# Will this change to a Trainium2 kernel pass its check?

The kernel runs 3 model parts in a row (ditxl, bertb, codegen350) on the 8 cores of one Trainium2 chip. It is written with Tile and Bass and kept as a source tree under src/, which a build step joins into one file. The check builds it, runs it in the instruction-level simulator with the race detector on, and compares the outputs with a reference. The source before the change passes.

## The change

~~~diff
--- a/src/bertb/layer.py
+++ b/src/bertb/layer.py
@@ -10,7 +10,6 @@
 DVE = "S0 S1 S2 T0 S3 T1 S4 T2 S5 T3 X0 T4 T5 X1"
 def run(c):
     loads.vectors(c)
-    loads.following(c)
     qkv.values_sp(c)
     loads.late(c)
     codegen.run(c)
@@ -30,8 +29,9 @@
     proj.pe(c)
     mlp.up_pe(c)
     mlp.down_pe(c)
+    prep.keys_pe(c, range(6))
     mlp.columns_pe(c)
-    prep.keys_pe(c, range(prep.FILLS))
+    prep.keys_pe(c, range(6, prep.FILLS))
     warm(c, 6, c.a["ck"][:, 0, :, :].rearrange("p h f -> p (h f)"), bank=6)
     preload(c, AF.Exp)
     for m in range(6):
--- a/src/bertb/loads.py
+++ b/src/bertb/loads.py
@@ -3,8 +3,8 @@
 from src.bertb.config import MY_T
 from src.bertb.plan import VECTORS
 from src.ditxl.loads import LOADS as BEFORE
-PARTS = {"up": 6, "q": 2, "k": 2, "v": 2, "o": 2, "next_up": 2, "next_down": 2, "down": 6}
-NAMES = [n for w in ("up", "q", "k", "v", "o", *VECTORS, "next_up", "next_down", "down") for n in (names(w, PARTS[w]) if w in PARTS else [w])]
+PARTS = {"up": 6, "q": 2, "k": 2, "v": 2, "o": 2, "down": 6}
+NAMES = [n for w in ("up", "q", "k", "v", "o", *VECTORS, "down") for n in (names(w, PARTS[w]) if w in PARTS else [w])]
 AT = {n: BEFORE + i for i, n in enumerate(NAMES)}
 LOADS = BEFORE + len(NAMES)
 KEYS = dict(zip(VECTORS, ("b_v", "b_o", "g_a", "b_a", "b_down", "g_m", "b_m")))
@@ -20,9 +20,6 @@
 def vectors(c):
     for n in VECTORS:
         issue(c, AT[n], c.a[n][:], c.x[f"bertb_{KEYS[n]}"][:].partition_broadcast(MY_T))
-def following(c):
-    for n in ("up", "down"):
-        issue_parts(c, AT, f"next_{n}", PARTS[f"next_{n}"], c.a[f"cw_{n}"][:], c.x[f"codegen350_w_{n}"][:, :].rearrange("(k p) c -> p k c", p=128))
 def late(c):
     c.sp.wait_ge(c.s.rx_k, PER_SEND)
     issue_parts(c, AT, "down", PARTS["down"], c.a["bw_down"][:], c.x["bertb_w_down"][:, :].rearrange("(k p) c -> p k c", p=128))
--- a/src/codegen350/attn.py
+++ b/src/codegen350/attn.py
@@ -65,7 +65,7 @@
 def back_pe(c):
     a, pe, s = c.a, c.pe, c.s
     pe.wait_ge(s.cs_dve, 4)
-    pe.wait_ge(s.cj_act, 1)
+    pe.wait_ge(s.cj_act, 2)
     for i in range(4):
         last = pe.transpose(back(c)[:, i, :], a["cp"][:, i].rearrange("p j b -> p (j b)"), a["id_b"][0:GROUPS, 0:GROUPS])
     last.then_inc(s.cv_pe, 1)
--- a/src/codegen350/layer.py
+++ b/src/codegen350/layer.py
@@ -17,12 +17,13 @@
     attn.values_pe(c)
     mlp.heads_pe(c)
     mlp.sum_pe(c)
+    qkv.rows(c, range(5, 8), True)
     qkv.act(c)
     mlp.up_act(c)
     preload(c, AF.Exp)
     attn.softmax_act(c)
     mlp.act(c)
-    qkv.rows_dve(c)
+    qkv.rows(c, range(5), False)
     qkv.dve(c)
     attn.softmax_dve(c)
     attn.values_dve(c)
--- a/src/codegen350/loads.py
+++ b/src/codegen350/loads.py
@@ -1,9 +1,9 @@
 from src.bertb.mlp import y_all
 from src.common.exchange import PER_SEND, PER_SHARED
-from src.common.stream import issue
+from src.common.stream import issue, issue_parts, names
 from src.bertb.loads import LOADS as BEFORE
 from src.codegen350.config import B, I, J
-NAMES = ["cos", "sin", "wq", "wk", "wv", "k0", "k1", "k2", "k3", "bd", "o0", "o1", "v0", "v1", "v2", "v3"]
+NAMES = ["cos", "sin", "wq", "wk", "wv", "k0", "k1", "k2", "k3", *names("up", 2), *names("down", 2), "bd", "o0", "o1", "v0", "v1", "v2", "v3"]
 AT = {n: BEFORE + i for i, n in enumerate(NAMES)}
 LOADS = BEFORE + len(NAMES)
 def cache(c, name, out, past):
@@ -18,6 +18,8 @@
     for i, n in enumerate("qkv"):
         issue(c, AT[f"w{n}"], a["cw"][:, i, :, :], x[f"codegen350_w_{n}"][:, :].rearrange("(k p) c -> p k c", p=128))
     cache(c, "k", a["ck"], x["codegen350_k_past"])
+    for n in ("up", "down"):
+        issue_parts(c, AT, n, 2, a[f"cw_{n}"][:], x[f"codegen350_w_{n}"][:, :].rearrange("(k p) c -> p k c", p=128))
     issue(c, AT["bd"], a["cbd"][:], x["codegen350_b_down"][:].partition_broadcast(B))
 def late(c):
     c.sp.wait_ge(c.s.bd_pe, 1)
--- a/src/codegen350/mlp.py
+++ b/src/codegen350/mlp.py
@@ -1,9 +1,8 @@
 from concourse import mybir
 from src.common import exchange
 from src.common.blocks import by_tiles
-from src.common.stream import landed
+from src.common.stream import landed, names
 from src.codegen350.config import B, COL_UP, D, HM, KT
-from src.bertb.loads import parts
 from src.codegen350.loads import AT
 AF, ALU = mybir.ActivationFunctionType, mybir.AluOpType
 WIDE = 512
@@ -11,8 +10,8 @@
 def at(n):
     return slice(WIDE * n, WIDE * n + WIDE)
 def up_pe(c):
-    for i in parts("next_up"):
-        c.pe.wait_ge(*landed(c, i))
+    for n in names("up", 2):
+        c.pe.wait_ge(*landed(c, AT[n]))
     c.pe.wait_ge(c.s.cj_dve, 1)
     outs = [c.a.bank(7)[:, B * m : B * m + B] for m in range(HM)]
     by_tiles(c.nc, outs, lambda m, k: c.a["cw_up"][:, k, 128 * m : 128 * m + 128], lambda m, k: c.a["chT"][:, k, :], KT).then_inc(c.s.cu_pe, 1)
@@ -29,8 +28,8 @@
         last = c.pool.tensor_tensor(c.a["cx"][:, lo:hi], c.a["crows"][:, src : src + hi - lo], c.a["cbd"][:, lo:hi], ALU.add)
     last.then_inc(c.s.cx_pool, 1)
 def down_pe(c):
-    for i in parts("next_down"):
-        c.pe.wait_ge(*landed(c, i))
+    for n in names("down", 2):
+        c.pe.wait_ge(*landed(c, AT[n]))
     c.pe.wait_ge(c.s.cu_act, 1)
     for n in (0, 1):
         for m in range(HM):
@@ -62,7 +61,7 @@
     v.tensor_copy(a["cslice"][:], a.bank(6)[0:B, 0:128]).then_inc(s.cd_dve, 1)
     v.wait_ge(s.cx_pool, 1)
     v.wait_ge(s.rx_sum, exchange.PER_SEND)
-    v.tensor_tensor(a["cy"][:], a["call"][:].rearrange("p r f -> p (r f)"), a["cx"][:], ALU.add).then_inc(s.cd_dve, 1)
+    result(c, v, 0)
 def send_parts(c):
     c.pool.wait_ge(c.s.cd_dve, 1)
     c.pool.wait_ge(c.s.cd_act, 1)
@@ -70,4 +69,9 @@
 def send_slice(c):
     c.pool.wait_ge(c.s.cd_dve, 2)
     exchange.gather(c, c.a["call"][:], c.a["cslice"][:], c.s.rx_sum)
+    c.pool.wait_ge(c.s.rx_sum, exchange.PER_SEND)
+    result(c, c.pool, 1)
+def result(c, engine, n):
+    total = c.a["call"][:].rearrange("p r f -> p (r f)")[:, at(n)]
+    engine.tensor_tensor(c.a["cy"][:, at(n)], total, c.a["cx"][:, at(n)], ALU.add)
 
--- a/src/codegen350/qkv.py
+++ b/src/codegen350/qkv.py
@@ -3,24 +3,30 @@
 from src.common.stream import landed
 from src.codegen350.config import B, COL_B, COL_G, HALF, J, KT, SCALE, XT
 from src.codegen350.loads import AT
-ALU = mybir.AluOpType
+ALU, AF = mybir.AluOpType, mybir.ActivationFunctionType
 def heads(ps):
     return ps[:, 0 : 2 * B].rearrange("p (h b) -> p h b", h=2)
 def by_block(ap):
     return ap.rearrange("p (j i) -> p j i", j=J)
-def rows_dve(c):
-    c.dve.wait_ge(c.s.rx_x3, PER_SEND)
-    for k in range(KT):
+def rows(c, ks, on_act):
+    engine = c.act if on_act else c.dve
+    engine.wait_ge(c.s.rx_x3, PER_SEND)
+    for k in ks:
         at = HALF * (k % XT)
         g, b = (c.a["cols"][:, col + k : col + k + 1] for col in (COL_G, COL_B))
-        last = c.dve.tensor_scalar(c.a["chT"][:, k, :].rearrange("p (r t) -> p r t", r=2), c.a["bxT3_all"][:, 6:8, at : at + HALF], g, b, op0=ALU.mult, op1=ALU.add)
-    last.then_inc(c.s.cj_dve, 1)
+        out, src = c.a["chT"][:, k, :].rearrange("p (r t) -> p r t", r=2), c.a["bxT3_all"][:, 6:8, at : at + HALF]
+        if on_act:
+            last = c.act.activation(out, src, AF.Identity, bias=b, scale=g)
+        else:
+            last = c.dve.tensor_scalar(out, src, g, b, op0=ALU.mult, op1=ALU.add)
+    last.then_inc(c.s.cj_act if on_act else c.s.cj_dve, 1)
 def pe(c):
     a, pe = c.a, c.pe
     pe.wait_ge(*landed(c, AT["wv"]))
     pe.wait_ge(c.s.ct_pool, 2)
     pe.wait_ge(c.s.ct_dve, 1)
     pe.wait_ge(c.s.cj_dve, 1)
+    pe.wait_ge(c.s.cj_act, 1)
     q, kn, vn = heads(a.bank(0)), a.bank(5)[:, 0:B], a.bank(6)[:, 0:B]
     for k in range(KT):
         for out, w, opens in (
--- a/src/ditxl/layer.py
+++ b/src/ditxl/layer.py
@@ -39,6 +39,7 @@
     mod.first_pe(c)
     mod.pack_pe(c)
     ln1.columns_pe(c)
+    qkv.warm_pe(c)
     steps(c, ATTN_PE, {"Q": qkv.pair_pe, "V": qkv.value_pe, "S": attn.scores_pe, "T": attn.turn_pe, "M": mod.second_pe, "X": attn.mix_pe})
     warm(c, 8, c.a["dw_qkv"][:, 0, :, :].rearrange("p w e -> p (w e)"))
     gates.pe(c, (6, 7, 0))
--- a/src/ditxl/qkv.py
+++ b/src/ditxl/qkv.py
@@ -1,4 +1,5 @@
 from concourse import mybir
+from src.common.blocks import warm
 from src.common.stream import landed
 from src.ditxl.config import CHUNK, COL_K, E, KT, MY_E, SCALE
 from src.ditxl.loads import AT
@@ -6,6 +7,11 @@
 PAIRS = (6, 4, 6, 6)
 def ones(c):
     c.pool.memset(c.a["dv"][:, :, :, E : E + 1], 1.0).then_inc(c.s.q_pool, 1)
+def warm_pe(c):
+    c.pe.wait_ge(c.s.m_dve, 3)
+    for n in ("wq", "wk", "wv"):
+        c.pe.wait_ge(*landed(c, AT[n]))
+    warm(c, 8, c.a["dw_qkv"][:, 0, :, :].rearrange("p w e -> p (w e)"))
 def pair_pe(c, n):
     h, which = divmod(n, 2)
     if n == 0:
~~~

## Review

The diff splits qkv.rows between the Activation engine and DVE, raises the wait in back_pe to cj_act 2, and adds a cj_act wait in qkv.pe. This look asks where cj_act, cj_dve, cx_pool, rx_sum, cd_dve, cd_act, rx_x3 and the tiles chT, cy and call occur in src/.

~~~text
$ grep -rnE 'cj_act|cj_dve|cx_pool|rx_sum|cd_dve|cd_act|rx_x3|"chT"|"cy"|"call"|"cx"' src
src/schedule.py:26:    nc.sync.dma_start(out=outs[2][:, :], in_=a["cy"][:])
src/bertb/mlp.py:65:    exchange.gather(c, a["bxT3_all"][:], a["bxT3"][:], s.rx_x3)
src/bertb/mlp.py:66:    g.wait_ge(s.rx_x3, exchange.PER_SEND)
src/codegen350/mlp.py:16:    c.pe.wait_ge(c.s.cj_dve, 1)
src/codegen350/mlp.py:18:    by_tiles(c.nc, outs, lambda m, k: c.a["cw_up"][:, k, 128 * m : 128 * m + 128], lambda m, k: c.a["chT"][:, k, :], KT).then_inc(c.s.cu_pe, 1)
src/codegen350/mlp.py:29:        last = c.pool.tensor_tensor(c.a["cx"][:, lo:hi], c.a["crows"][:, src : src + hi - lo], c.a["cbd"][:, lo:hi], ALU.add)
src/codegen350/mlp.py:30:    last.then_inc(c.s.cx_pool, 1)
src/codegen350/mlp.py:56:    c.act.copy(*half(c, 1)).then_inc(c.s.cd_act, 1)
src/codegen350/mlp.py:60:    v.tensor_copy(*half(c, 0)).then_inc(s.cd_dve, 1)
src/codegen350/mlp.py:62:    v.tensor_copy(a["cslice"][:], a.bank(6)[0:B, 0:128]).then_inc(s.cd_dve, 1)
src/codegen350/mlp.py:63:    v.wait_ge(s.cx_pool, 1)
src/codegen350/mlp.py:64:    v.wait_ge(s.rx_sum, exchange.PER_SEND)
src/codegen350/mlp.py:65:    v.tensor_tensor(a["cy"][:], a["call"][:].rearrange("p r f -> p (r f)"), a["cx"][:], ALU.add).then_inc(s.cd_dve, 1)
src/codegen350/mlp.py:67:    c.pool.wait_ge(c.s.cd_dve, 1)
src/codegen350/mlp.py:68:    c.pool.wait_ge(c.s.cd_act, 1)
src/codegen350/mlp.py:71:    c.pool.wait_ge(c.s.cd_dve, 2)
src/codegen350/mlp.py:72:    exchange.gather(c, c.a["call"][:], c.a["cslice"][:], c.s.rx_sum)
src/codegen350/attn.py:18:    pe.wait_ge(c.s.cj_dve, 2)
src/codegen350/attn.py:23:    pe.wait_ge(c.s.cj_dve, 3)
src/codegen350/attn.py:68:    pe.wait_ge(s.cj_act, 1)
src/codegen350/plan.py:11:        ("chT", (128, KT, B), BF), 
src/codegen350/plan.py:16:        ("crecv", (B, 8, 128), BF), ("cslice", (B, 128), F32), ("call", (B, 8, 128), F32), 
src/codegen350/plan.py:17:        ("cx", (B, D), F32), ("cy", (B, D), BF),
src/codegen350/loads.py:24:    c.sp.wait_ge(c.s.rx_x3, PER_SEND)
src/codegen350/qkv.py:12:    c.dve.wait_ge(c.s.rx_x3, PER_SEND)
src/codegen350/qkv.py:16:        last = c.dve.tensor_scalar(c.a["chT"][:, k, :].rearrange("p (r t) -> p r t", r=2), c.a["bxT3_all"][:, 6:8, at : at + HALF], g, b, op0=ALU.mult, op1=ALU.add)
src/codegen350/qkv.py:17:    last.then_inc(c.s.cj_dve, 1)
src/codegen350/qkv.py:23:    pe.wait_ge(c.s.cj_dve, 1)
src/codegen350/qkv.py:32:            last = pe.matmul(out, w, a["chT"][:, k, :], start=opens and k == 0, stop=k == KT - 1, skip_group_check=True)
src/codegen350/qkv.py:42:    last.then_inc(c.s.cj_dve, 1)
src/codegen350/qkv.py:47:    last.then_inc(c.s.cj_dve, 1)
src/codegen350/qkv.py:50:    c.act.copy(c.a["cvn"][:], c.a.bank(6)[:, 0:B]).then_inc(c.s.cj_act, 1)
~~~

The grep listed every place: cj_act gets one increment at qkv.py:50, cy is read at schedule.py:26, and no listed wait asks for cd_dve 3. Starting from the diff's hunks in src/codegen350/mlp.py, this look asks what order now stands around up_pe, the cx writes, send_slice and the write of cy.

~~~text
$ cat -n src/codegen350/mlp.py | sed -n '1,74p'
1	from concourse import mybir
2	from src.common import exchange
3	from src.common.blocks import by_tiles
4	from src.common.stream import landed
5	from src.codegen350.config import B, COL_UP, D, HM, KT
6	from src.bertb.loads import parts
7	from src.codegen350.loads import AT
8	AF, ALU = mybir.ActivationFunctionType, mybir.AluOpType
9	WIDE = 512
10	PARTS = (2, 3)
11	def at(n):
12	    return slice(WIDE * n, WIDE * n + WIDE)
13	def up_pe(c):
14	    for i in parts("next_up"):
15	        c.pe.wait_ge(*landed(c, i))
16	    c.pe.wait_ge(c.s.cj_dve, 1)
17	    outs = [c.a.bank(7)[:, B * m : B * m + B] for m in range(HM)]
18	    by_tiles(c.nc, outs, lambda m, k: c.a["cw_up"][:, k, 128 * m : 128 * m + 128], lambda m, k: c.a["chT"][:, k, :], KT).then_inc(c.s.cu_pe, 1)
19	def up_act(c):
20	    c.act.wait_ge(c.s.cu_pe, 1)
21	    for m in range(HM):
22	        bias = c.a["cols"][:, COL_UP + m : COL_UP + m + 1]
23	        last = c.act.activation(c.a["chidT"][:, m, :], c.a.bank(7)[:, B * m : B * m + B], AF.Gelu_apprx_tanh, bias=bias)
24	    last.then_inc(c.s.cu_act, 1)
25	def rows_pool(c):
26	    c.pool.wait_ge(c.s.cx_in, 16)
27	    c.pool.wait_ge(*landed(c, AT["bd"]))
28	    for lo, hi, src in ((0, 768, 0), (768, 1024, 0)):
29	        last = c.pool.tensor_tensor(c.a["cx"][:, lo:hi], c.a["crows"][:, src : src + hi - lo], c.a["cbd"][:, lo:hi], ALU.add)
30	    last.then_inc(c.s.cx_pool, 1)
31	def down_pe(c):
32	    for i in parts("next_down"):
33	        c.pe.wait_ge(*landed(c, i))
34	    c.pe.wait_ge(c.s.cu_act, 1)
35	    for n in (0, 1):
36	        for m in range(HM):
37	            c.pe.matmul(c.a.bank(PARTS[n])[0:B, :], c.a["chidT"][:, m, :], c.a["cw_down"][:, m, at(n)], start=m == 0, stop=False)
38	def heads_pe(c):
39	    for n in ("o0", "o1"):
40	        c.pe.wait_ge(*landed(c, AT[n]))
41	    c.pe.wait_ge(c.s.cv_dve, 3)
42	    for n in (0, 1):
43	        for h in (0, 1):
44	            last = c.pe.matmul(c.a.bank(PARTS[n])[0:B, :], c.a["cmixT"][:, h, :], c.a["cw_o"][:, h, at(n)], start=False, stop=h == 1)
45	        last.then_inc(c.s.cd_pe, 1)
46	def sum_pe(c):
47	    c.pe.wait_ge(c.s.rx_part, exchange.PER_SEND)
48	    ps = c.a.bank(6)[0:B, 0:128]
49	    for r in range(8):
50	        last = c.pe.matmul(ps, c.a["id_b"][0:B, 0:B], c.a["crecv"][:, r, :], start=r == 0, stop=r == 7)
51	    last.then_inc(c.s.cd_pe, 1)
52	def half(c, n):
53	    return c.a["cpart"][:, 4 * n : 4 * n + 4, :].rearrange("p s f -> p (s f)"), c.a.bank(PARTS[n])[0:B, :]
54	def act(c):
55	    c.act.wait_ge(c.s.cd_pe, 2)
56	    c.act.copy(*half(c, 1)).then_inc(c.s.cd_act, 1)
57	def dve(c):
58	    a, v, s = c.a, c.dve, c.s
59	    v.wait_ge(s.cd_pe, 1)
60	    v.tensor_copy(*half(c, 0)).then_inc(s.cd_dve, 1)
61	    v.wait_ge(s.cd_pe, 3)
62	    v.tensor_copy(a["cslice"][:], a.bank(6)[0:B, 0:128]).then_inc(s.cd_dve, 1)
63	    v.wait_ge(s.cx_pool, 1)
64	    v.wait_ge(s.rx_sum, exchange.PER_SEND)
65	    v.tensor_tensor(a["cy"][:], a["call"][:].rearrange("p r f -> p (r f)"), a["cx"][:], ALU.add).then_inc(s.cd_dve, 1)
66	def send_parts(c):
67	    c.pool.wait_ge(c.s.cd_dve, 1)
68	    c.pool.wait_ge(c.s.cd_act, 1)
69	    exchange.all_to_all(c, c.a["crecv"][:], c.a["cpart"][:], c.s.rx_part)
70	def send_slice(c):
71	    c.pool.wait_ge(c.s.cd_dve, 2)
72	    exchange.gather(c, c.a["call"][:], c.a["cslice"][:], c.s.rx_sum)
~~~

Those lines showed rows_pool writing cx on Pool, the DVE waiting for cx_pool 1 before cy, and up_pe waiting for cj_dve but not for cj_act. From the diff's hunk in src/codegen350/layer.py, this look asks whether qkv.pe, with its new cj_act wait, precedes up_pe, and which steps precede qkv.rows on the Activation engine and send_slice on Pool.

~~~text
$ cat -n src/codegen350/layer.py | sed -n '1,50p'
1	from concourse import mybir
2	from src.codegen350 import attn, loads, mlp, qkv
3	from src.common.blocks import preload
4	AF = mybir.ActivationFunctionType
5	SENDS = 17
6	def run(c):
7	    loads.rows(c)
8	    mlp.send_parts(c)
9	    mlp.rows_pool(c)
10	    mlp.send_slice(c)
11	    c.pool.wait_ge(c.s.tx, SENDS * c.pool.remote_dma_broadcast_local_sem_inc)
12	    qkv.pe(c)
13	    mlp.up_pe(c)
14	    attn.scores_pe(c)
15	    mlp.down_pe(c)
16	    attn.back_pe(c)
17	    attn.values_pe(c)
18	    mlp.heads_pe(c)
19	    mlp.sum_pe(c)
20	    qkv.act(c)
21	    mlp.up_act(c)
22	    preload(c, AF.Exp)
23	    attn.softmax_act(c)
24	    mlp.act(c)
25	    qkv.rows_dve(c)
26	    qkv.dve(c)
27	    attn.softmax_dve(c)
28	    attn.values_dve(c)
29	    mlp.dve(c)
~~~

The layer showed qkv.pe ahead of up_pe on PE, qkv.act opening the Activation steps, and rows_pool ahead of send_slice on Pool. Open hazards: the reader of cy against two engines, the DMA queue order of the loads, and missing waits. The first grep pointed to src/schedule.py:26: what orders that read of cy after both halves?

~~~text
$ cat -n src/schedule.py | sed -n '1,60p'
1	from src.bertb import layer as bertb
2	from src.bertb.plan import PLAN as BERTB
3	from src.codegen350 import layer as codegen350
4	from src.codegen350.plan import PLAN as CODEGEN350
5	from src.common import consts
6	from src.common.arena import Arena
7	from src.common.exchange import PER_SHARED
8	from src.common.order import Ctx, section
9	from src.ditxl import layer as ditxl
10	from src.ditxl.plan import PLAN as DITXL
11	def program(tc, ins, outs):
12	    nc = tc.nc
13	    a = Arena(nc, [consts.PLAN, DITXL, BERTB, CODEGEN350])
14	    c = Ctx(tc, a, ins)
15	    with section(c, "ditxl"):
16	        ditxl.run(c)
17	    late = [(c.s.rx_y, PER_SHARED, "dy_dram"), (c.s.rx_y1, PER_SHARED, "by_dram")]
18	    with section(c, "bertb", late=late):
19	        bertb.run(c)
20	    y, by_owner = outs[0], a.made["dy_dram"][:, :].rearrange("(r h i) d -> h r i d", r=8, h=2)
21	    for half, lo in ((0, 384), (1, 0)):
22	        nc.sync.dma_start(out=y[lo : lo + 384, :].rearrange("(r i) d -> r i d", i=48), in_=by_owner[half])
23	    with section(c, "codegen350"):
24	        codegen350.run(c)
25	    nc.sync.dma_start(out=outs[1][:, :], in_=a.made["by_dram"][:, :])
26	    nc.sync.dma_start(out=outs[2][:, :], in_=a["cy"][:])
~~~

schedule.py showed the DMA that reads cy standing after the codegen350 section with no wait written at line 26. schedule.py:8 imports Ctx and section from src/common/order.py. This look asks how a section separates its instructions from what follows, and which edges it gives between engines and the Tile-ordered DMA.

~~~text
$ cat -n src/common/order.py | sed -n '1,75p'
1	from contextlib import contextmanager
2	def steps(c, order, table):
3	    for step in order.split():
4	        f = table[step[0]]
5	        f(c, int(step[1:])) if step[1:] else f(c)
6	@contextmanager
7	def section(c, name, late=()):
8	    done = {}
9	    c.a.used.clear()
10	    with c.tc.tile_critical(name=name, done=done):
11	        yield
12	        for n, engine in (("pe", c.pe), ("act", c.act), ("dve", c.dve), ("pool", c.pool)):
13	            engine.drain().then_inc(getattr(c.s, f"end_{name}_{n}"), 1)
14	        late = {n: (sem, count) for sem, count, n in late}
15	        used = [t[:] for n, t in c.a.used.items() if n not in late] + [c.a.psum[:]]
16	        for n in ("pe", "act", "dve", "pool"):
17	            done[getattr(c.s, f"end_{name}_{n}"), 1] = used
18	        for n, key in late.items():
19	            done[key] = [c.a.made[n][:]]
20	class Sems:
21	    def __init__(self, tc):
22	        self.__dict__["tc"] = tc
23	    def __getattr__(self, name):
24	        self.__dict__[name] = self.tc.alloc_semaphore(f"k_{name}", fresh=name.startswith("rx"))
25	        return self.__dict__[name]
26	class Ctx:
27	    def __init__(self, tc, arena, ins):
28	        self.tc, self.nc, self.a, self.x = tc, tc.nc, arena, ins
29	        self.pe, self.act, self.dve, self.pool, self.sp = tc.nc.tensor, tc.nc.scalar, tc.nc.vector, tc.nc.gpsimd, tc.nc.sync
30	        self.s = Sems(tc)
31	        self.ring = [getattr(self.s, f"load{i}") for i in range(24)]
~~~

order.py:13-17 showed that each section ends with drains on PE, Activation, DVE and Pool, signalling the tiles used, so the DMA of cy follows both engines. From the diff's hunk in src/bertb/layer.py, this look asks where codegen.run and prep.keys_pe stand, and what stands ahead of qkv.rows on the Activation engine and DVE.

~~~text
$ cat -n src/bertb/layer.py | sed -n '1,70p'
1	from concourse import mybir
2	from src.common.blocks import preload, warm
3	from src.common.order import steps
4	from src.bertb import attn, loads, mlp, proj, qkv
5	from src.codegen350 import loads as codegen, prep
6	from src.ditxl import mlp as ditxl
7	AF = mybir.ActivationFunctionType
8	SENDS = 15
9	PE = "S0 S1 S2 S3 T0 S4 T1 S5 T2 X0 T3 T4 T5 X1"
10	DVE = "S0 S1 S2 T0 S3 T1 S4 T2 S5 T3 X0 T4 T5 X1"
11	def run(c):
12	    loads.vectors(c)
13	    loads.following(c)
14	    qkv.values_sp(c)
15	    loads.late(c)
16	    codegen.run(c)
17	    codegen.late(c)
18	    qkv.pool(c)
19	    ditxl.y_send(c)
20	    qkv.residual(c)
21	    proj.pool(c)
22	    prep.turn(c, c.pool, 0, c.s.ct_pool)
23	    prep.twice(c)
24	    mlp.pool(c)
25	    c.pool.wait_ge(c.s.tx, SENDS * c.pool.remote_dma_broadcast_local_sem_inc)
26	    prep.clear(c)
27	    qkv.pe(c)
28	    warm(c, 8, c.a["bw_qkv"][:, 0, 0, 0:512])
29	    steps(c, PE, {"S": attn.scores_pe, "T": attn.turn_pe, "X": attn.mix_pe})
30	    proj.pe(c)
31	    mlp.up_pe(c)
32	    mlp.down_pe(c)
33	    mlp.columns_pe(c)
34	    prep.keys_pe(c, range(prep.FILLS))
35	    warm(c, 6, c.a["ck"][:, 0, :, :].rearrange("p h f -> p (h f)"), bank=6)
36	    preload(c, AF.Exp)
37	    for m in range(6):
38	        attn.exp_act(c, m)
39	    preload(c, AF.Gelu_apprx_tanh)
40	    mlp.up_act(c)
41	    prep.keys_out(c, (0, 1, 2, 3, 4, 5, 6, 8, 10))
42	    qkv.dve(c)
43	    steps(c, DVE, {"S": attn.max_dve, "T": attn.turn_dve, "X": attn.mix_dve})
44	    proj.dve(c)
45	    mlp.up_dve(c)
46	    prep.turn(c, c.dve, 1, c.s.ct_dve)
47	    mlp.dve(c)
48	    prep.keys_out(c, prep.ON_DVE)
~~~

bertb/layer.py showed keys_pe after columns_pe today, codegen.run on the load queue after loads.late, and DVE keys_out after mlp.dve. Moving six fills ahead of columns_pe opens a bank-sharing and a deadlock hazard. From the import at layer.py:5, this look asks which banks fills 0 to 5 take and what they wait for.

~~~text
$ cat -n src/codegen350/prep.py | sed -n '1,75p'
1	from concourse import mybir
2	from src.common.blocks import transposes
3	from src.common.stream import landed
4	from src.codegen350.config import I, J, TURNED
5	from src.codegen350.loads import AT
6	ALU = mybir.AluOpType
7	FILLS = TURNED // 8
8	BANKS = (1, 2, 3, 4)
9	ON_DVE = (7, 9, 11)
10	def turn(c, engine, which, sem):
11	    a = c.a
12	    for n in ("cos", "sin", "wk" if which else "wq"):
13	        engine.wait_ge(*landed(c, AT[n]))
14	    engine.wait_ge(c.s.bu_pe, 3)
15	    w = a["cw"][:, which].rearrange("p k (h e) -> p (k h) e", h=2)[:, :, 0:32].rearrange("p n (i two) -> p n i two", two=2)
16	    even, odd = w[:, :, :, 0], w[:, :, :, 1]
17	    cos, sin = (a[t][:].unsqueeze(1).to_broadcast([128, 16, 16]) for t in ("ccos", "csin"))
18	    t = a["crot"][:, :, 16 * which : 16 * which + 16]
19	    for i, (x, y) in enumerate(((even, cos), (odd, sin), (odd, cos), (even, sin))):
20	        engine.tensor_tensor(t[:, i], x, y, ALU.mult)
21	    engine.drain()
22	    engine.tensor_tensor(even, t[:, 0], t[:, 1], ALU.subtract)
23	    engine.tensor_tensor(odd, t[:, 2], t[:, 3], ALU.add).then_inc(sem, 1)
24	def twice(c):
25	    c.pool.drain()
26	    for h in (0, 1):
27	        for s in (0, 1):
28	            last = c.pool.tensor_copy(c.a["cwq2"][:, h, :, 64 * s : 64 * s + 64], c.a["cw"][:, 0, :, 64 * h : 64 * h + 64])
29	    last.then_inc(c.s.ct_pool, 1)
30	def clear(c):
31	    for t in ("cqb", "cpb", "cprod"):
32	        last = c.pool.memset(c.a[t][:], 0.0)
33	    last.then_inc(c.s.ct_pool, 1)
34	def done_with(c, n):
35	    return (c.s.ck_dve, ON_DVE.index(n) + 1) if n in ON_DVE else (c.s.ck_act, n + 1 - sum(m < n for m in ON_DVE))
36	def keys_pe(c, fills):
37	    for n in fills:
38	        if n == 0:
39	            for j in range(J):
40	                c.pe.wait_ge(*landed(c, AT[f"k{j}"]))
41	            c.pe.wait_ge(c.s.bu_act, 3)
42	        if n >= 4:
43	            c.pe.wait_ge(*done_with(c, n - 4))
44	        units = [divmod(u, 2) for u in range(8 * n, 8 * n + 8)]
45	        ins = [c.a["ck"][:, g % I, g // I, 128 * pair : 128 * pair + 128] for g, pair in units]
46	        transposes(c.nc, c.a.bank16(BANKS[n % 4]), ins, c.a["id_b"]).then_inc(c.s.ck_pe, 1)
47	def keys_out(c, fills):
48	    for n in fills:
49	        on_dve = n in ON_DVE
50	        (c.dve if on_dve else c.act).wait_ge(c.s.ck_pe, n + 1)
51	        out = c.a["ckT"][:, 8 * n : 8 * n + 8, :].rearrange("p g s -> p (g s)")
52	        (c.dve.tensor_copy if on_dve else c.act.copy)(out, c.a.bank16(BANKS[n % 4])).then_inc(c.s.ck_dve if on_dve else c.s.ck_act, 1)
~~~

prep.py:8, 35-46 and 52 showed fills writing banks 1 to 4 after loads k0 to k3 and bu_act 3, fills 4 and 5 also waiting for the Activation engine's copies. bertb/layer.py:31-33 and 40-47 point to bertb/mlp.py: which banks do up_pe, down_pe and columns_pe hold, and when are they read?

~~~text
$ cat -n src/bertb/mlp.py | sed -n '1,80p'
1	from concourse import mybir
2	from src.common import exchange, norms
3	from src.common.arena import BF
4	from src.common.blocks import by_tiles, transposes
5	from src.common.stream import landed
6	from src.bertb import proj
7	from src.bertb.config import D, EPS, HM, KT, MY_T, T
8	from src.bertb.loads import AT, parts
9	ALU, AF = mybir.AluOpType, mybir.ActivationFunctionType
10	WIDE = 8 * MY_T
11	OUT = ((6, slice(0, MY_T)), (7, slice(64, 64 + MY_T)))
12	def up_pe(c):
13	    for i in parts("up"):
14	        c.pe.wait_ge(*landed(c, i))
15	    c.pe.wait_ge(c.s.bp_dve, 5)
16	    for i in range(3):
17	        outs = [c.a.bank(3 + i)[:, MY_T * m : MY_T * m + MY_T] for m in range(8)]
18	        w = lambda m, k: c.a["bw_up"][:, k, 128 * (8 * i + m) : 128 * (8 * i + m) + 128]
19	        by_tiles(c.nc, outs, w, lambda m, k: c.a["bx1T"][:, MY_T * k : MY_T * k + MY_T], KT).then_inc(c.s.bu_pe, 1)
20	def up_dve(c):
21	    for i in range(3):
22	        c.dve.wait_ge(c.s.bu_pe, i + 1)
23	        bias = c.a["cols2"][:, 8 * i : 8 * i + 8].unsqueeze(2).to_broadcast([128, 8, MY_T])
24	        ps = c.a.bank(3 + i)[:, 0:WIDE]
25	        c.dve.tensor_tensor(ps.rearrange("p (m t) -> p m t", m=8), ps.rearrange("p (m t) -> p m t", m=8), bias, ALU.add).then_inc(c.s.bu_dve, 1)
26	def up_act(c):
27	    for i in range(3):
28	        c.act.wait_ge(c.s.bu_dve, i + 1)
29	        c.act.activation(c.a["bhidT"][:, WIDE * i : WIDE * i + WIDE], c.a.bank(3 + i)[:, 0:WIDE], AF.Gelu_apprx_tanh).then_inc(c.s.bu_act, 1)
30	def down_pe(c):
31	    for i in parts("down"):
32	        c.pe.wait_ge(*landed(c, i))
33	    c.pe.wait_ge(c.s.bu_act, 3)
34	    lhsTs = [c.a["bhidT"][:, MY_T * m : MY_T * m + MY_T] for m in range(HM)]
35	    proj.two_chunks(c, lhsTs, [c.a["bw_down"][:, m, :] for m in range(HM)], OUT).then_inc(c.s.bd_pe, 1)
36	def columns_pe(c):
37	    c.pe.wait_ge(c.s.bd_dve, 4)
38	    ins = [c.a["bxn"][:, 128 * k : 128 * k + 128] for k in range(KT)]
39	    transposes(c.nc, c.a.bank16(0)[:, 0 : KT * MY_T], ins, c.a["id_b"]).then_inc(c.s.bd_pe, 1)
40	def dve(c):
41	    a, s, v = c.a, c.s, c.dve
42	    v.wait_ge(s.bd_pe, 1)
43	    v.wait_ge(s.b_pool, 4)
44	    proj.add_rows(c, OUT, s.bd_dve, 1)
45	    for n in ("bgm", "bbm"):
46	        v.wait_ge(*landed(c, AT[n]))
47	    v.drain()
48	    v.scalar_tensor_tensor(a["bt"][:], a["bx1"][:], a["bmv"][:, 0:1], a["bgm"][:], op0=ALU.subtract, op1=ALU.mult)
49	    v.wait_ge(s.b_pool, 5)
50	    v.drain()
51	    v.scalar_tensor_tensor(a["by"][:], a["bt"][:], a["brstd"][:], a["bbm"][:], op0=ALU.mult, op1=ALU.add).then_inc(s.bd_dve, 1)
52	    v.drain()
53	    norms.stats(c.nc, a["by"][:], 256, a["bst"][:], a["bmv"][:], again=(0,)).then_inc(s.bd_dve, 1)
54	    v.wait_ge(s.b_pool, 6)
55	    norms.shift_scale(c.nc, a["bxn"][:], a["by"][:], a["bmv"][:, 0:1], a["brstd"][:]).then_inc(s.bd_dve, 1)
56	    v.wait_ge(s.bd_pe, 2)
57	    v.tensor_copy(a["bxT3"][:], a.bank16(0)[:, 0 : KT * MY_T]).then_inc(s.bd_dve, 1)
58	def pool(c):
59	    a, s, g = c.a, c.s, c.pool
60	    g.wait_ge(s.bd_dve, 1)
61	    norms.rstd(c, a["brstd"][:], a["bmv"][:, 1:2], EPS).then_inc(s.b_pool, 1)
62	    g.wait_ge(s.bd_dve, 3)
63	    norms.rstd(c, a["brstd"][:], a["bmv"][:, 1:2], EPS).then_inc(s.b_pool, 1)
64	    g.wait_ge(s.bd_dve, 5)
65	    exchange.gather(c, a["bxT3_all"][:], a["bxT3"][:], s.rx_x3)
66	    g.wait_ge(s.rx_x3, exchange.PER_SEND)
67	    exchange.gather_rows(c, y_all(c)[:, :], a["by"][:], s.rx_y1)
68	def y_all(c):
69	    return c.a.dram("by_dram", (T, D), BF)
~~~

bertb/mlp.py:11, 17, 29, 33, 35 and 39 showed banks 3 to 5 read before bu_act 3, down_pe in 6 and 7, and columns_pe in 0. Its drains at 47, 50 and 52 and Pool's in prep.py open a new hazard: result reads cx on Pool behind rows_pool. Does any drain stand in exchange.gather, and how do issue and landed count?

~~~text
$ grep -rnE 'drain\(|def (gather|all_to_all|issue|issue_parts|landed|names|send|broadcast)\(|ring|remote_dma|COL_G|"cols"|cw_up|cw_down|trigger' src/common
src/common/stream.py:1:def landed(c, i):
src/common/stream.py:2:    return c.ring[i % len(c.ring)], 16 * (i // len(c.ring) + 1)
src/common/stream.py:3:def issue(c, i, out, src):
src/common/stream.py:4:    r = len(c.ring)
src/common/stream.py:6:        c.sp.wait_ge(c.ring[i % r], 16 * (i // r))
src/common/stream.py:7:    c.sp.dma_start(out=out, in_=src).then_inc(c.ring[i % r], 16)
src/common/stream.py:8:def names(name, n):
src/common/stream.py:10:def issue_parts(c, at, name, n, out, src):
src/common/order.py:13:            engine.drain().then_inc(getattr(c.s, f"end_{name}_{n}"), 1)
src/common/order.py:31:        self.ring = [getattr(self.s, f"load{i}") for i in range(24)]
src/common/consts.py:8:        ("cols", (128, 128), F32),
src/common/consts.py:20:    g.drain()
src/common/consts.py:24:    g.drain()
src/common/consts.py:30:    g.drain()
src/common/exchange.py:3:def send(c, out, src, rx, **how):
src/common/exchange.py:4:    return c.pool.remote_dma_broadcast_einops(out, src, rx, c.s.tx, **how)
src/common/exchange.py:5:def gather(c, out, src, rx):
src/common/exchange.py:7:def all_to_all(c, out, src, rx):
src/common/norms.py:7:    nc.vector.drain()
src/common/norms.py:11:    c.pool.drain()
~~~

The lines showed no drain in src/common/exchange.py, and stream.py:2-7 showed issue waiting for the previous turn of its ring slot. From Pool's write of cx at mlp.py:29 and its unguarded read in result, this look asks what the documentation says about two dependent instructions on one engine and about drain.

~~~text
$ grep -rnE '[Ss]ame[- ]engine|\bdrain\b.*(write|read|race|pipeline|order|RAW|retire)|race detector' docs
(library or docs, not printed)
~~~

The docs answered in part: the same-engine page for Pool is docs/trainium-docs/engines/04-gpsimd-engine.md, whose line 145 speaks of the race detector and of an unwaited pair; the vector page holds separate rules. This look asks which Pool pairs that page counts, and whether waits or other Pool instructions between write and read of cx would order them.

~~~text
$ cat -n docs/trainium-docs/engines/04-gpsimd-engine.md | sed -n '118,180p'
(library or docs, not printed)
~~~

Lines 133-145 of that page, on raw Bass, name one hazard: a Pool instruction whose input partitions were written by another Q7 core, one Pool instruction earlier. They say that the simulator's race detector reports that pair when no wait stands between; elementwise pairs on equal partitions were left undecided. Following cx from mlp.py:29, this look asks whether the libraries' own text says how the race detector treats same-engine pairs, Pool and drain.

~~~text
$ grep -rnE '([Rr]ace.?[Dd]etect|detect_race|RaceDet|happens.before).*([Pp]ool|[Gg]p[Ss]imd|engine|drain|order)|([Ss]ame.engine|drain).*(race|RAW|hazard|complet|retire|in flight|pipelin)|(Pool|GpSimd|gpsimd).*(race|in flight|RAW|overlap)' lib/concourse
(library or docs, not printed)
~~~

The library lines did not show the detector's rule for same-engine pairs, so that rule stays open, as do the bank and m_dve order of qkv.warm_pe and the order of cols on the Activation engine. Between Pool's write and read of cx stand the waits for cd_dve 2 and rx_sum, but no wait for cx_pool and, in the read lines, no drain. Which result does the check give for that pair?

## Verdict

1. cy is now written half by DVE, half by Pool. Its DMA (schedule.py:26) follows the drains of order.py:13-17: closed.
2. Heaviest risk: rows_pool writes cx[0:768] and cx[768:1024] on Pool (mlp.py:28-30) and increments cx_pool. Before, DVE read cx after cx_pool 1 (mlp.py:63-65). Now Pool's result reads cx[512:1024] after waiting for cd_dve 2 and rx_sum. DVE makes its second cd_dve increment (line 62) before its cx_pool wait (line 63), so that count does not order cx; send_slice follows rows_pool at layer.py:9-10 with no drain, and the grep of src/common showed none in exchange.py. The Pool page warns, for raw Bass, of a Pool instruction whose input partitions were written by another Q7 core, one Pool instruction earlier, and says that the race detector reports that pair when no wait stands between; prep.py:21 and 25 drain in like places. Whether equal partitions exempt this pair was not shown; a data race is likely.
3. Fills 0 to 5 use banks 1 to 4 after bu_act 3 (prep.py:8, 41). up_act has then read banks 3 to 5; down_pe holds 6 and 7, columns_pe 0. Fills 4 and 5 wait for Activation copies, not DVE. Earlier users of banks 1 and 2 were not read: open, likely ordered.
4. up_pe follows qkv.pe on PE, which waits for cj_act 1; back_pe's count of 2 covers qkv.act.
5. The ring waits in stream.py:6 likely cover the renumbered loads. qkv.warm_pe's bank and m_dve count, and cols on Activation, remain open.

Forecast: data race.

## The check

~~~text
tile_stack_ditxl_bertb_codegen350.py: 37 modules, 1655 lines
E   concourse.bass_interp.WorkerRaceCondition: Worker process crashed during simulation: 3 (exit code 1), 4 (exit code 1), 5 (exit code 1), 6 (exit code 1), 7 (exit code 1), 8 (exit code 1)
E   Worker 3 raised bass_rust.RaceCondition: Single-core race (core 2)
E   READ(timed_kernel/cx_2573) without proper synchronization with prior op WRITE(timed_kernel/cx_2573) which is Pool instruction #79, but this READ is only synchronized with Pool instructions through #78.
E   Prior Instruction I-2574 :  PL TensorTensor wait:S[k_load10]>=64 out=[dt.float32@timed_kernel/cx_2573_set:[[1024, 96], [1, 768]]] in=[dt.bfloat16@timed_kernel/crows_2564_set:[[768, 96], [1, 768]], dt.bfloat16@timed_kernel/cbd_1722_set:[[1024, 96], [1, 768]]] op=AluOpType.add  layer=timed_kernel
E   Current Instruction I-2582 :  PL TensorTensor wait:S[k_rx_sum]>=16 out=[dt.bfloat16@timed_kernel/cy_2581_set+512:[[1024, 96], [1, 512]]] in=[dt.float32@timed_kernel/call_2577_set+512:[[1024, 96], [1, 512]], dt.float32@timed_kernel/cx_2573_set+512:[[1024, 96], [1, 512]]] op=AluOpType.add  layer=timed_kernel
E   Prior WRITE AP: PhysicalAccessPattern(ap=[[1024, 96], [1, 768]], offset=0, dtype=dt.float32, dynamic_ap_info=None, memref='timed_kernel/cx_2573', memsetref='timed_kernel/cx_2573_set', shape_register=None, bass_ap=None)
E   Current READ AP: PhysicalAccessPattern(ap=[[1024, 96], [1, 512]], offset=512, dtype=dt.float32, dynamic_ap_info=None, memref='timed_kernel/cx_2573', memsetref='timed_kernel/cx_2573_set', shape_register=None, bass_ap=None)
E   Shadow view of prior WRITE:2456
E   Shadow view of current READ:2469
E   Prior Instruction Traceback:
E     File "test_sim_stack_ditxl_bertb_codegen350.py", line 1161, in test_tile_stack_ditxl_bertb_codegen350
E       _rtest()
E     File "test_sim_stack_ditxl_bertb_codegen350.py", line 867, in test_tile_stack_ditxl_bertb_codegen350
E       _ret = tile_stack_ditxl_bertb_codegen350_kernel(tc, ins, outs)
E     File "src/main.py:7, in tile_stack_ditxl_bertb_codegen350_kernel
E       schedule__program(tc, ins, outs)
E     File "src/schedule.py:24, in schedule__program
E       codegen350_layer__run(c)
E     File "src/codegen350/layer.py:9, in codegen350_layer__run
E       codegen350_mlp__rows_pool(c)
E     File "src/codegen350/mlp.py:28, in codegen350_mlp__rows_pool
E       last = c.pool.tensor_tensor(c.a["cx"][:, lo:hi], c.a["crows"][:, src : src + hi - lo], c.a["cbd"][:, lo:hi], codegen350_mlp__ALU.add)
E   Current Instruction Traceback:
E     File "test_sim_stack_ditxl_bertb_codegen350.py", line 1161, in test_tile_stack_ditxl_bertb_codegen350
E       _rtest()
E     File "test_sim_stack_ditxl_bertb_codegen350.py", line 867, in test_tile_stack_ditxl_bertb_codegen350
E       _ret = tile_stack_ditxl_bertb_codegen350_kernel(tc, ins, outs)
E     File "src/main.py:7, in tile_stack_ditxl_bertb_codegen350_kernel
E       schedule__program(tc, ins, outs)
E     File "src/schedule.py:24, in schedule__program
E       codegen350_layer__run(c)
E     File "src/codegen350/layer.py:10, in codegen350_layer__run
E       codegen350_mlp__send_slice(c)
E     File "src/codegen350/mlp.py:73, in codegen350_mlp__send_slice
E       codegen350_mlp__result(c, c.pool, 1)
E     File "src/codegen350/mlp.py:76, in codegen350_mlp__result
E       engine.tensor_tensor(c.a["cy"][:, codegen350_mlp__at(n)], total, c.a["cx"][:, codegen350_mlp__at(n)], codegen350_mlp__ALU.add)
E   caused by RuntimeError: in instruction I-2582: OpDebugInfo(OpDebugInfoData { op_name: None, tensorizer_id: None, filename: Some("tile_stack_ditxl_bertb_codegen350.py"), lineno: Some(1056), bass_funcname: Some("codegen350_mlp__result"), kernel_name: Some("test_tile_stack_ditxl_bertb_codegen350:timed_kernel"), 
E   (The other workers' errors are in this exception's `raised`, and on stderr.)
1 failed
~~~

## Finding the cause

The check answered that the Pool pair on cx is reported: instruction #79 writes cx[0:768], and result reads cx[512:1024] while synchronized only through #78. This patch makes Pool wait for cx_pool 1 ahead of result. Does the check then pass, and does it report anything from the hazards still open in qkv.warm_pe or qkv.rows?

The message is a single-core RaceCondition on cx between two Pool instructions: the write of cx[0:768] by rows_pool (mlp.py:28) and the read of cx[512:1024] by result (mlp.py:76), called from send_slice (mlp.py:73). The reader is synchronized only through Pool instruction #78, while the write is #79. Issue order on Pool did not synchronize the read with the write, and the waits between them, cd_dve 2 and rx_sum, do not carry it. Before the change DVE read cx, and its wait for cx_pool 1 covered both additions of rows_pool, the last of which makes that increment. The change moved columns 512 to 1023 to Pool by the added call result(c, c.pool, 1), without that wait.

~~~diff
--- a/src/codegen350/mlp.py
+++ b/src/codegen350/mlp.py
@@ -70,6 +70,7 @@
     c.pool.wait_ge(c.s.cd_dve, 2)
     exchange.gather(c, c.a["call"][:], c.a["cslice"][:], c.s.rx_sum)
     c.pool.wait_ge(c.s.rx_sum, exchange.PER_SEND)
+    c.pool.wait_ge(c.s.cx_pool, 1)
     result(c, c.pool, 1)
 def result(c, engine, n):
     total = c.a["call"][:].rearrange("p r f -> p (r f)")[:, at(n)]
~~~

The race on cx is likely gone, since Pool now waits for the increment made by the last addition of rows_pool, which stands earlier on Pool and so cannot block it. The check likely passes; the bank of qkv.warm_pe and cols on the Activation engine remain unread risks.

~~~text
tile_stack_ditxl_bertb_codegen350.py: 37 modules, 1656 lines
Relative error of output 0 in the simulator: 2.482e-03
Relative error of output 1 in the simulator: 4.500e-03
Relative error of output 2 in the simulator: 6.049e-03
1 passed
~~~

## Why

In src/codegen350/mlp.py, rows_pool writes cx on Pool and increments cx_pool with its last addition. The change moved columns 512 to 1023 of cy from DVE to Pool, through result called in send_slice, but the wait for cx_pool stayed on DVE alone. Pool's waits before that read, cd_dve 2 and rx_sum, did not order it after the write. The check raised a RaceCondition: the write of cx[0:768] is Pool instruction #79, and the read of cx[512:1024] was synchronized only through #78. With Pool's wait for cx_pool 1 before result as the sole edit, the next run passed. In these runs the reads of cx held where each reading engine had itself waited for cx_pool 1, and the check failed where Pool read cx behind its own write without that wait.

Read before the verdict: src/codegen350/mlp.py:1-74, src/codegen350/layer.py:1-50, src/schedule.py:1-60, src/common/order.py:1-75, src/bertb/layer.py:1-70, src/codegen350/prep.py:1-75, src/bertb/mlp.py:1-80, docs/trainium-docs/engines/04-gpsimd-engine.md:118-180.
